# Will this change to a Trainium2 kernel pass its check?

The kernel runs 3 model parts in a row (vith, minicpm2, bitnet) on the 8 cores of one Trainium2 chip. It is written with Tile and Bass and kept as a source tree under src/, which a build step joins into one file. The check builds it, runs it in the instruction-level simulator with the race detector on, and compares the outputs with a reference. The source before the change passes.

## The change

~~~diff
--- a/src/bitnet/norm.py
+++ b/src/bitnet/norm.py
@@ -18,6 +18,6 @@
     hT = k.kept["b.h1T"] = k.sbuf("b.h1T", [128, KT, BATCH])
     yield from rows.turned_norm(k, ("b.ss", "b.hn"), x[:BATCH, :], k.packed["bitnet_g_a"], hT)
     xres = k.kept["b.xres"] = k.sbuf("b.xres", [128, QC])
-    pid = nc.sync.partition_id()
-    nc.sync.dma_start(out=xres[:BATCH, :], in_=x[:BATCH, bass.ds(pid * QC, QC)])
+    pid = nc.scalar.partition_id()
+    nc.scalar.dma_start(out=xres[:BATCH, :], in_=x[:BATCH, bass.ds(pid * QC, QC)])
 
--- a/src/common/down.py
+++ b/src/common/down.py
@@ -1,21 +1,18 @@
 from src.common import transpose
 from src.common.kit import ALU
-from src.common.layer import SHARE, WIDE
 from src.common.weave import Wait
 from src.common.weave_cost import BIG, LANDED, pe
 CHUNKS = ((0, 512), (512, 1024), (1024, 1536))
 def scatter_shares(k, c, g, hid, w):
-    got = k.kept[f"{c.tag}.got{g.tag}"] = k.traffic.receive(g.tag, [[128, 8, SHARE]] * g.n)
+    got = k.kept[f"{c.tag}.got{g.tag}"] = k.traffic.receive(g.tag, [[128, 8, c.e]] * g.n)
     for n, i in enumerate(g.tiles):
-        part = k.sbuf(f"{c.tag}.part{i}", [128, WIDE])
+        part = k.sbuf(f"{c.tag}.part{i}", [128, c.d])
         for b, (lo, hi) in enumerate(CHUNKS):
             hi = min(hi, c.d)
             ps = k.bank(g, [128, hi - lo])
             for m in range(c.tiles):
                 k.nc.tensor.matmul(ps[:], hid[: c.rows, m, 128 * n : 128 * n + 128], w[: c.rows, m, lo:hi], start=m == 0, stop=m == c.tiles - 1)
             transpose.copy(k, "act" if b == 1 else "dve", part[:, lo:hi], ps[:])
-            if b == 0 and c.d < WIDE:
-                transpose.copy(k, "dve", part[:, c.d :], part[:, : WIDE - c.d])
             yield pe(c.tiles, hi - lo)
         x = k.traffic.piece([got[n]])
         x.scatter(got[n][:], part[:], "R (S u) (o f) -> S (o u) R f", o=8)
@@ -23,13 +20,13 @@
     yield Wait(LANDED if g.n == 1 else BIG)
 def sum_shares(k, c, g, x1):
     nc, got = k.nc, k.kept[f"{c.tag}.got{g.tag}"]
-    y = k.kept[f"{c.tag}.y{g.tag}"] = k.sbuf(f"{c.tag}.y{g.tag}", [128, g.n, SHARE])
+    y = k.kept[f"{c.tag}.y{g.tag}"] = k.sbuf(f"{c.tag}.y{g.tag}", [128, g.n, c.e])
     for t in range(g.n):
-        ps = k.bank(g, [128, SHARE])
+        ps = k.bank(g, [128, c.e])
         for r in range(8):
             nc.tensor.matmul(ps[:], k.ident[:], got[t][:, r, :], start=r == 0, stop=r == 7)
         nc.vector.scalar_tensor_tensor(out=y[:, t, :], in0=ps[:], scalar=c.branch, in1=x1[:, t, :], op0=ALU.mult, op1=ALU.add)
-        yield pe(8, SHARE)
+        yield pe(8, c.e)
 def deliver(k, c, g, out):
     whole = k.traffic.whole[c.tag]
     y, lo = k.kept[f"{c.tag}.y{g.tag}"], 128 * g.first
@@ -38,6 +35,6 @@
     for t in range(g.n):
         x.gather(rows[128 * t : 128 * t + 128, :], y[:, t, :], "R (o u) f -> S (R u) (o f)", o=8)
     x.arrive()
-    k.nc.sync.dma_start(out=out[lo : lo + g.tokens, :], in_=rows[:, : c.d])
+    k.nc.sync.dma_start(out=out[lo : lo + g.tokens, :], in_=rows)
     yield 0.0
 
--- a/src/common/exchange.py
+++ b/src/common/exchange.py
@@ -3,7 +3,7 @@
 SEMAPHORES = 30
 SLOTS = {"f": (7680, 6144), "b": (9216, 9216)}
 HELD = {"x": 5120}
-WHOLE = {"v": (512, 1536), "m": (512, 1536)}
+WHOLE = {"v": (512, 1280), "m": (512, 1536)}
 _BYTES = {**{f"{c}{n}": size for c, sizes in SLOTS.items() for n, size in enumerate(sizes)}, **HELD}
 REGIONS = [(f"x.{name}", size, ("end",)) for name, size in _BYTES.items()]
 class Traffic:
--- a/src/common/layer.py
+++ b/src/common/layer.py
@@ -1,6 +1,4 @@
 from dataclasses import dataclass
-WIDE = 1536
-SHARE = WIDE // 8
 @dataclass(frozen=True)
 class Prompt:
     tag: str
--- /dev/null
+++ b/src/common/widen.py
@@ -0,0 +1,34 @@
+from src.common.kit import ALU
+def pieces(narrow, wide):
+    e, w, f, out = narrow // 8, wide // 8, 0, []
+    while f < wide:
+        (to, at), (from_, col) = divmod(f, w), divmod(f % narrow, e)
+        n = min(w - at, e - col)
+        out.append((to, at, from_, col, n))
+        f += n
+    return out
+def groups(narrow, wide):
+    found = {}
+    for to, at, from_, col, n in pieces(narrow, wide):
+        found.setdefault((at, col, n), []).append((to, from_))
+    e, w = narrow // 8, wide // 8
+    cover = [(0, 0, e), (e, 0, w - e)]
+    order = [g for g in cover if g in found] + sorted(g for g in found if g not in cover)
+    assert order[:2] == cover
+    return [(*g, found[g]) for g in order]
+def prepare(k, region, narrow, wide):
+    table = groups(narrow, wide)
+    t = k.sbuf(region, [128, len(table), 128])
+    k.nc.gpsimd.memset(t[:], 0.0)
+    for g, (_, _, _, moves) in enumerate(table):
+        for to, from_ in moves:
+            d = t[:, g, 16 * to : 16 * to + 16]
+            k.nc.gpsimd.affine_select(out=d, in_=d, pattern=[[-1, 16]], compare_op=ALU.not_equal, fill=1.0, base=-16 * from_, channel_multiplier=1)
+    return t, table
+def widen(k, g, moved, rows, out):
+    t, table = moved
+    ps = k.bank(g, [128, out.shape[-1]])
+    for n, (at, col, count, _) in enumerate(table):
+        k.nc.tensor.matmul(ps[:, at : at + count], t[:, n, :], rows[:, col : col + count], start=n < 2, stop=n >= len(table) - 2, skip_group_check=True)
+    k.nc.scalar.copy(out=out, in_=ps[:])
+
--- a/src/minicpm2/enter.py
+++ b/src/minicpm2/enter.py
@@ -1,12 +1,16 @@
-from src.common import down, norms, owner
+from src.common import down, norms, owner, widen
 from src.common.weave import Wait
 from src.common.weave_cost import OUT
 from src.minicpm2.config import CFG, D
 from src.vith.config import CFG as VITH
 def run(k, g):
     owner.blank_mix(k, CFG, g)
-    yield from down.sum_shares(k, VITH, g, k.kept[f"v.x1e{g.tag}"])
+    yield from down.sum_shares(k, VITH, g, k.kept[f"v.x1d{g.tag}"])
+    x = k.kept[f"m.x{g.tag}"] = k.sbuf(f"m.x{g.tag}", [128, g.n, CFG.e])
+    for t in range(g.n):
+        widen.widen(k, g, k.kept["widen"], k.kept[f"v.y{g.tag}"][:, t, :], x[:, t, :])
+        yield 0.6
     yield Wait(OUT)
-    h = yield from norms.own_rms(k, CFG, g, "m.n1", k.kept[f"v.y{g.tag}"], k.own["minicpm2_g_a"], D)
+    h = yield from norms.own_rms(k, CFG, g, "m.n1", x, k.own["minicpm2_g_a"], D)
     owner.gather_turned(k, CFG, g, "h1", h)
 
--- a/src/minicpm2/mid.py
+++ b/src/minicpm2/mid.py
@@ -6,7 +6,7 @@
     yield from k.stream.need("m.wo")
     yield Wait(LANDED)
     mz = owner.turned_mix(k, CFG, g)
-    yield from owner.output_product(k, CFG, g, mz, k.kept["m.wo"], k.kept[f"v.y{g.tag}"])
+    yield from owner.output_product(k, CFG, g, mz, k.kept["m.wo"], k.kept[f"m.x{g.tag}"])
     x1 = k.kept[f"m.x1{g.tag}"]
     yield Wait(OUT)
     h = yield from norms.own_rms(k, CFG, g, "m.n2", x1, k.own["minicpm2_g_m"], D)
--- a/src/minicpm2/plan.py
+++ b/src/minicpm2/plan.py
@@ -1,5 +1,4 @@
 from src.common.group import BULK, FAST
-from src.common.layer import SHARE, WIDE
 from src.minicpm2.config import COLS, D, KT, MINE, MT, WIDTH
 E = D // 8
 BOTH = lambda s: (f"{s}.f", f"{s}.b")
@@ -7,7 +6,7 @@
     t, n = g.tag, g.n
     enter, qkv, att, mid, mlp = ((f"m.{s}.{t}",) for s in ("in", "qkv", "att", "mid", "mlp"))
     return [
-        (f"m.n1s{t}", 2 * n * 4, enter), (f"m.n1j{t}", E * 4, enter), (f"m.n1h{t}", n * E * 2, enter),
+        (f"m.x{t}", n * E * 2, mid), (f"m.n1s{t}", 2 * n * 4, enter), (f"m.n1j{t}", E * 4, enter), (f"m.n1h{t}", n * E * 2, enter),
         (f"m.h1T{t}", KT * n * 32, qkv), (f"m.h1g{t}", 8 * KT * n * 32, qkv),
         *[(f"m.{s}{j}{t}", n * b, qkv) for s, b in (("raw", 256), ("ra", 512), ("rb", 512)) for j in range(2)], (f"m.vT{t}", n * 256, qkv),
         (f"m.negmax{t}", n * MINE * 2, att), (f"m.rs{t}", MINE * 4, att), *[(f"m.p{j}{t}", 4 * MINE * 256, att) for j in range(2)],
@@ -16,8 +15,8 @@
         (f"m.n2s{t}", 2 * n * 4, mid), (f"m.n2j{t}", E * 4, mid), (f"m.n2h{t}", n * E * 2, mid),
         (f"m.h2T{t}", KT * n * 32, mlp), (f"m.h2g{t}", 8 * KT * n * 32, mlp),
         *[(f"m.silu{j}{t}", n * 512, mlp) for j in range(2)], (f"m.hid{t}", MT * n * 256, mlp),
-        *[(f"m.part{i}", WIDE * 2, mlp) for i in g.tiles], *[(f"m.got{i}", 8 * SHARE * 2, mlp) for i in g.tiles],
-        (f"m.y{t}", n * SHARE * 2, (f"out.m{t}", "b.norm") if t == "f" else (f"out.m{t}",)),
+        *[(f"m.part{i}", D * 2, mlp) for i in g.tiles],
+        (f"m.y{t}", n * E * 2, (f"out.m{t}", "b.norm") if t == "f" else (f"out.m{t}",)),
     ]
 REGIONS = [
     *[(f"m.w{n}", KT * c * 2, BOTH("m.qkv")) for n, c in (("q", COLS), ("k", WIDTH), ("v", WIDTH))],
--- a/src/schedule.py
+++ b/src/schedule.py
@@ -7,7 +7,7 @@
 from src.bitnet import plan as b_plan
 from src.bitnet import qkv as b_qkv
 from src.bitnet import weights as b_weights
-from src.common import consts, down, exchange, owner
+from src.common import consts, down, exchange, owner, widen
 from src.common.group import BULK, FAST
 from src.common.weave import weave
 from src.minicpm2 import attention as m_attention
@@ -32,7 +32,7 @@
 PACKED = b_config.PACKED
 OWN_BYTES = 2 * sum(n // 8 for _, n in OWN_ROWS)
 ALWAYS = [("c.ident", 256), ("c.ident32", 512), ("c.ones", 256), ("c.cols", 512), ("c.eps", 32), ("c.masks", 512), ("c.swap", 256),
-          ("c.unit", 512), ("c.own", OWN_BYTES), ("c.packed", 4 * sum(n // 128 for _, n in PACKED))]
+          ("c.unit", 512), ("c.own", OWN_BYTES), ("c.widen", 10 * 256), ("c.packed", 4 * sum(n // 128 for _, n in PACKED))]
 LONG = ["b.turn", "m.turn", "m.q", "m.k", "m.v", "v.mzf", "v.mzb", "v.xresf", "v.xresb", "v.qk", "v.v"]
 FIRST = [("c.cols16", 256), ("c.eighths", OWN_BYTES), ("c.spread", 256), ("c.packed16", 2 * sum(n // 128 for _, n in PACKED))]
 REGIONS = [*[(n, b, ("end",)) for n, b in ALWAYS], *[(n, b, ("prepare",)) for n, b in FIRST], *v_plan.REGIONS, *m_plan.REGIONS, *b_plan.REGIONS, *exchange.REGIONS]
@@ -48,6 +48,7 @@
     for g in (FAST, BULK):
         owner.blank_mix(k, v_config.CFG, g)
     m_qkv.prepare(k)
+    k.kept["widen"] = widen.prepare(k, "c.widen", v_config.D, m_config.D)
     v_start.run(k)
     k.kept["prepare"] = own, columns
 def _prepare(k):
--- a/src/vith/mid.py
+++ b/src/vith/mid.py
@@ -1,6 +1,5 @@
 from src.common import norms, owner
 from src.common.kit import ALU, F32
-from src.common.layer import SHARE, WIDE
 from src.common.weave import Wait
 from src.common.weave_cost import LANDED, OUT
 from src.vith.config import CFG, D
@@ -15,18 +14,6 @@
     yield Wait(OUT)
     h = yield from norms.own_layer_norm(k, CFG, g, "v.n2", x1, sums[:], k.own["vith_g_m"], k.own["vith_b_m"], D)
     owner.gather_turned(k, CFG, g, "h2", h)
-    x1d = k.sbuf(f"v.x1d{g.tag}", [128, g.n, e], F32)
+    x1d = k.kept[f"v.x1d{g.tag}"] = k.sbuf(f"v.x1d{g.tag}", [128, g.n, e], F32)
     nc.vector.tensor_tensor(out=x1d[:], in0=x1[:], in1=k.own["vith_b_down"].unsqueeze(1).to_broadcast([128, g.n, e]), op=ALU.add)
-    x1e = k.kept[f"v.x1e{g.tag}"] = k.sbuf(f"v.x1e{g.tag}", [128, g.n, SHARE], F32)
-    rows = lambda o: slice(16 * o, 16 * o + 16)
-    k.stream.send([x1e, x1d], [(x1e[rows(to), :, at : at + n], x1d[rows(from_), :, col : col + n]) for to, at, from_, col, n in pieces()], ahead=16)
-def pieces():
-    out, e, f = [], D // 8, 0
-    while f < WIDE:
-        to, at = divmod(f, SHARE)
-        from_, col = divmod(f % D, e)
-        n = min(SHARE - at, e - col)
-        out.append((to, at, from_, col, n))
-        f += n
-    return out
 
--- a/src/vith/plan.py
+++ b/src/vith/plan.py
@@ -1,20 +1,19 @@
 from src.common.group import BULK, FAST
-from src.common.layer import SHARE, WIDE
 from src.vith.config import COLS, D, KT, MINE, MT, WIDTH
 E = D // 8
 BOTH = lambda s: (f"{s}.f", f"{s}.b")
 def _group(g):
     t, n = g.tag, g.n
-    att, mid, mlp, end = ((f"{s}.{t}",) for s in ("v.att", "v.mid", "v.mlp", "m.mid"))
+    att, mid, mlp = ((f"{s}.{t}",) for s in ("v.att", "v.mid", "v.mlp"))
     return [
         (f"v.p0{t}", n * 1024, att), (f"v.p1{t}", n * 1024, att), (f"v.negmax{t}", n * MINE * 2, att), (f"v.rs{t}", MINE * 4, att),
         (f"v.mix{t}", n * COLS * 2, mid), (f"v.mixg{t}", n * E * 2, mid), (f"v.mz{t}", n * KT * 96, mid),
         (f"v.x1{t}", n * E * 4, mid), (f"v.sum{t}", n * 4, mid), (f"v.xres{t}", n * E * 4, mid),
         (f"v.n2s{t}", 3 * n * 4, mid), (f"v.n2j{t}", E * 4, mid), (f"v.n2h{t}", n * E * 2, mid),
-        (f"v.x1d{t}", n * E * 4, mlp), (f"v.x1e{t}", n * SHARE * 4, mlp),
+        (f"v.x1d{t}", n * E * 4, (f"m.in.{t}",)),
         (f"v.h2T{t}", KT * n * 32, mlp), (f"v.h2g{t}", 8 * KT * n * 32, mlp), (f"v.hid{t}", MT * n * 256, mlp),
-        *[(f"v.part{i}", WIDE * 2, mlp) for i in g.tiles], *[(f"v.got{i}", 8 * SHARE * 2, mlp) for i in g.tiles],
-        (f"v.y{t}", n * SHARE * 2, (*end, f"out.v{t}")),
+        *[(f"v.part{i}", D * 2, mlp) for i in g.tiles],
+        (f"v.y{t}", n * E * 2, (f"m.in.{t}", f"out.v{t}")),
     ]
 REGIONS = [
     *[(f"v.xt{i}", 2 * D, ("start",)) for i in range(4)], *[(f"v.hn{i}", 2 * D, ("start",)) for i in range(4)],
~~~

## Review

The change takes vith's part tiles and whole buffer from 1536 to 1280 columns, removes the got regions, adds widen.py and moves one bitnet load to the scalar queue. How does exchange.py place the receive slots?

~~~text
$ cat -n src/common/exchange.py | sed -n '1,42p'
1	from contextlib import contextmanager
2	CHIP = [list(range(8))]
3	SEMAPHORES = 30
4	SLOTS = {"f": (7680, 6144), "b": (9216, 9216)}
5	HELD = {"x": 5120}
6	WHOLE = {"v": (512, 1536), "m": (512, 1536)}
7	_BYTES = {**{f"{c}{n}": size for c, sizes in SLOTS.items() for n, size in enumerate(sizes)}, **HELD}
8	REGIONS = [(f"x.{name}", size, ("end",)) for name, size in _BYTES.items()]
9	class Traffic:
10	    def __init__(self, k):
11	        self.taken, self.turn = 0, dict.fromkeys(SLOTS, 1)
12	        self.slots = {name: k.sbuf(f"x.{name}", [128, size // 2]) for name, size in _BYTES.items()}
13	        self.whole = {name: k.nc.dram_tensor(f"{name}_whole", list(shape), k.bf16) for name, shape in WHOLE.items()}
14	        self.outs = [*(t[:] for t in self.slots.values()), *(t[:, :] for t in self.whole.values())]
15	    def receive(self, chain, shapes):
16	        self.turn[chain] = turn = 1 - self.turn[chain]
17	        views, at = [], 0
18	        for shape in shapes:
19	            n = 1
20	            for m in shape[1:]:
21	                n *= m
22	            view = self.slots[f"{chain}{turn}"][:, at : at + n]
23	            views.append(view if len(shape) == 2 else view.rearrange("p (a b) -> p a b", a=shape[1]))
24	            at += (n + 15) // 16 * 16
25	        return views
26	    def piece(self, outs):
27	        self.taken += 1
28	        return Piece(self.handle, self.handle.sems[self.taken - 1], list(outs))
29	class Piece:
30	    def __init__(self, handle, sem, outs):
31	        self.handle, self.sem, self.outs, self.due = handle, sem, outs, 0
32	    def gather(self, out, in_, pattern, **sizes):
33	        self.due += self.handle.remote_dma_broadcast_einops(out, in_, remote_sem=self.sem, repeat=pattern, sizes=sizes or None)
34	    def scatter(self, out, in_, pattern, **sizes):
35	        self.due += self.handle.remote_dma_broadcast_einops(out, in_, remote_sem=self.sem, rearrange=pattern, sizes=sizes or None)
36	    def arrive(self):
37	        self.handle.wait_inc(self.sem, self.due, acquire=self.outs)
38	@contextmanager
39	def traffic(k):
40	    k.traffic = Traffic(k)
41	    with k.tc.collective(replica_groups=CHIP, shared_outs=k.traffic.outs, sems=SEMAPHORES) as k.traffic.handle:
42	        yield
~~~

How does group.py hand out banks?

~~~text
$ cat -n src/common/group.py | sed -n '1,21p'
1	from dataclasses import dataclass
2	@dataclass(frozen=True)
3	class Group:
4	    tag: str
5	    tiles: tuple
6	    banks: tuple
7	    @property
8	    def n(self):
9	        return len(self.tiles)
10	    @property
11	    def first(self):
12	        return self.tiles[0]
13	    @property
14	    def tokens(self):
15	        return 128 * len(self.tiles)
16	    @property
17	    def own(self):
18	        return 16 * len(self.tiles)
19	ALL = Group("a", (0, 1, 2, 3), (0, 1, 2, 3, 4, 5, 6, 7))
20	FAST = Group("f", (0,), (0, 1, 2))
21	BULK = Group("b", (1, 2, 3), (3, 4, 5, 6, 7))
~~~

group.py gave fast banks 0 to 2 and bulk 3 to 7. The widen product sets start on two column ranges of one bank, then accumulates over both. Which lines of docs state what start clears in PSUM, and what a second start in the same bank does to earlier columns?

~~~text
$ grep -rnE 'start=|skip_group_check|zero region|pending|accumulat' docs
(library or docs, not printed)
~~~

The docs grep pointed to docs/trainium-docs/memories/02-psum.md line 13 and 06-advanced-details.md line 154: a start clears written bits over a whole bank for the quadrants written. Does the PSUM page state what the simulator does for a second start in the bank?

~~~text
$ grep -rnE 'start=|zero region|simulat|interp|first_mm|has_written' docs/trainium-docs/memories/02-psum.md
(library or docs, not printed)
~~~

The PSUM page lines 156 to 173 gave the rule: while two groups are open in one bank and quadrant, the second one's start clears the first one's bits there, and in the simulator no message says so if skip_group_check is set. Hazards: that clear, arena room, scatter alignment. What do lines 124 to 175 state exactly?

~~~text
$ cat -n docs/trainium-docs/memories/02-psum.md | sed -n '124,175p'
(library or docs, not printed)
~~~

Lines 156 to 173 settle that, with the group check skipped, a group's start that clears the bits of another group still adding gives wrong numbers, not an error. Hazards still open: arena room, sending of 160-wide shares, scalar queue. What does down.py do in lines 1 to 42?

~~~text
$ cat -n src/common/down.py | sed -n '1,42p'
1	from src.common import transpose
2	from src.common.kit import ALU
3	from src.common.layer import SHARE, WIDE
4	from src.common.weave import Wait
5	from src.common.weave_cost import BIG, LANDED, pe
6	CHUNKS = ((0, 512), (512, 1024), (1024, 1536))
7	def scatter_shares(k, c, g, hid, w):
8	    got = k.kept[f"{c.tag}.got{g.tag}"] = k.traffic.receive(g.tag, [[128, 8, SHARE]] * g.n)
9	    for n, i in enumerate(g.tiles):
10	        part = k.sbuf(f"{c.tag}.part{i}", [128, WIDE])
11	        for b, (lo, hi) in enumerate(CHUNKS):
12	            hi = min(hi, c.d)
13	            ps = k.bank(g, [128, hi - lo])
14	            for m in range(c.tiles):
15	                k.nc.tensor.matmul(ps[:], hid[: c.rows, m, 128 * n : 128 * n + 128], w[: c.rows, m, lo:hi], start=m == 0, stop=m == c.tiles - 1)
16	            transpose.copy(k, "act" if b == 1 else "dve", part[:, lo:hi], ps[:])
17	            if b == 0 and c.d < WIDE:
18	                transpose.copy(k, "dve", part[:, c.d :], part[:, : WIDE - c.d])
19	            yield pe(c.tiles, hi - lo)
20	        x = k.traffic.piece([got[n]])
21	        x.scatter(got[n][:], part[:], "R (S u) (o f) -> S (o u) R f", o=8)
22	        x.arrive()
23	    yield Wait(LANDED if g.n == 1 else BIG)
24	def sum_shares(k, c, g, x1):
25	    nc, got = k.nc, k.kept[f"{c.tag}.got{g.tag}"]
26	    y = k.kept[f"{c.tag}.y{g.tag}"] = k.sbuf(f"{c.tag}.y{g.tag}", [128, g.n, SHARE])
27	    for t in range(g.n):
28	        ps = k.bank(g, [128, SHARE])
29	        for r in range(8):
30	            nc.tensor.matmul(ps[:], k.ident[:], got[t][:, r, :], start=r == 0, stop=r == 7)
31	        nc.vector.scalar_tensor_tensor(out=y[:, t, :], in0=ps[:], scalar=c.branch, in1=x1[:, t, :], op0=ALU.mult, op1=ALU.add)
32	        yield pe(8, SHARE)
33	def deliver(k, c, g, out):
34	    whole = k.traffic.whole[c.tag]
35	    y, lo = k.kept[f"{c.tag}.y{g.tag}"], 128 * g.first
36	    rows = whole[lo : lo + g.tokens, :]
37	    x = k.traffic.piece([rows])
38	    for t in range(g.n):
39	        x.gather(rows[128 * t : 128 * t + 128, :], y[:, t, :], "R (o u) f -> S (R u) (o f)", o=8)
40	    x.arrive()
41	    k.nc.sync.dma_start(out=out[lo : lo + g.tokens, :], in_=rows[:, : c.d])
42	    yield 0.0
~~~

The widen result is consumed by own_rms and by output_product in owner.py. How does owner.py use the residual tile, and over which widths, in lines 1 to 43?

~~~text
$ cat -n src/common/owner.py | sed -n '1,43p'
1	from src.common.kit import ALU, F32
2	from src.common.weave_cost import pe
3	def blank_mix(k, c, g):
4	    t = k.kept[f"{c.tag}.mz{g.tag}"] = k.sbuf(f"{c.tag}.mz{g.tag}", [128, c.kt, g.n, 48])
5	    k.nc.gpsimd.memset(t[:], 0.0)
6	def turn(k, c, out, rows):
7	    k.nc.vector.transpose(out=out.rearrange("p (l b) u -> p b l u", l=2), in_=rows.rearrange("p (e b) -> p b e", b=c.nb))
8	def send_mix(k, c, g, mix):
9	    [mixg] = k.traffic.receive(g.tag, [[128, g.n, c.e]])
10	    k.kept[f"{c.tag}.mixg{g.tag}"] = mixg
11	    x = k.traffic.piece([mixg])
12	    x.scatter(mixg[:], mix[:], "R (S u) i f -> S (R u) i f")
13	    x.arrive()
14	def turned_mix(k, c, g):
15	    mz, mixg = k.kept[f"{c.tag}.mz{g.tag}"], k.kept[f"{c.tag}.mixg{g.tag}"]
16	    for t in range(g.n):
17	        turn(k, c, mz[:, :, t, 16:32], mixg[:, t, :])
18	    return mz
19	def output_product(k, c, g, mz, w, residual, sums=None):
20	    nc = k.nc
21	    x1 = k.kept[f"{c.tag}.x1{g.tag}"] = k.sbuf(f"{c.tag}.x1{g.tag}", [128, g.n, c.e], F32)
22	    for t in range(g.n):
23	        ps = k.bank(g, [128, c.e])
24	        for f in range(c.kt):
25	            for half in range(2):
26	                for j in range(4):
27	                    at = c.e * (2 * j + half)
28	                    first, last = f == half == 0, f == c.kt - 1 and half == 1
29	                    nc.tensor.matmul(ps[32 * j : 32 * j + 32, :], mz[:, f, t, 16 - 16 * half : 48 - 16 * half], w[:, f, at : at + c.e], start=first, stop=last)
30	        kw = {} if sums is None else {"accum_out": sums[:, t : t + 1]}
31	        nc.vector.scalar_tensor_tensor(out=x1[:, t, :], in0=ps[:], scalar=c.branch, in1=residual[:, t, :], op0=ALU.mult, op1=ALU.add, **kw)
32	        yield pe(8 * c.kt, 40)
33	def gather_turned(k, c, g, name, h):
34	    hT = k.sbuf(f"{c.tag}.{name}T{g.tag}", [128, c.kt, g.n, 16])
35	    for t in range(g.n):
36	        turn(k, c, hT[:, :, t, :], h[:, t, :])
37	    [out] = k.traffic.receive(g.tag, [[128, 8, c.kt * g.own]])
38	    k.kept[f"{c.tag}.{name}g{g.tag}"] = out
39	    x = k.traffic.piece([out])
40	    x.gather(out[:], hT[:].rearrange("p f i u -> p (f i u)"), "R p c -> S p R c")
41	    x.arrive()
42	def tokens(g, gathered, f):
43	    return gathered[:, :, g.own * f : g.own * f + g.own]
~~~

Widths and the count of matmuls in the widen table depend on the two model widths. Which D does src/vith/config.py set for the narrow side?

~~~text
$ cat -n src/vith/config.py | sed -n '1,19p'
1	from src.common.layer import Prompt
2	D, HEADS, WIDTH, HIDDEN = 1280, 16, 80, 5120
3	KT = D // 128
4	MINE = HEADS // 8
5	COLS = MINE * WIDTH
6	MT = HIDDEN // 8 // 128
7	SCALE = 0.111803399
8	AUG = 96
9	CFG = Prompt("v", D, 128, MT, 1.0)
10	EIGHT = ("core_a", "core_b", "hbm")
11	SHARDS = {
12	    "vith_w_q": (None, EIGHT), "vith_w_k": (None, EIGHT), "vith_w_v": (None, EIGHT),
13	    "vith_b_q": (EIGHT,), "vith_b_k": (EIGHT,), "vith_b_v": (EIGHT,),
14	    "vith_w_up": (None, EIGHT), "vith_b_up": (EIGHT,), "vith_w_down": (EIGHT, None),
15	}
16	PACKED = [("vith_g_a", D), ("vith_b_a", D)]
17	HEAD_COLUMNS = [("vith_b_q", COLS, WIDTH), ("vith_b_k", COLS, WIDTH)]
18	COLUMNS = [("vith_b_up", HIDDEN // 8, 128)]
19	OWN_ROWS = [("vith_b_o", D), ("vith_b_down", D), ("vith_g_m", D), ("vith_b_m", D)]
~~~

Which D does src/minicpm2/config.py set for the wide side, so that the ten blocks of the widen table can be worked out?

~~~text
$ cat -n src/minicpm2/config.py | sed -n '1,16p'
1	from src.common.layer import Prompt
2	D, HEADS, WIDTH, HIDDEN = 1536, 24, 64, 3840
3	KT = D // 128
4	MINE = 3
5	COLS = MINE * WIDTH
6	MT, ROWS = 4, 120
7	SCALE, BRANCH = 0.125, 0.194
8	AUG = 64
9	CFG = Prompt("m", D, ROWS, MT, BRANCH)
10	EIGHT = ("core_a", "core_b", "hbm")
11	SHARDS = {
12	    "minicpm2_w_q": (None, EIGHT), "minicpm2_w_k": (None, EIGHT), "minicpm2_w_v": (None, EIGHT),
13	    "minicpm2_w_gate": (None, EIGHT), "minicpm2_w_up": (None, EIGHT), "minicpm2_w_down": (EIGHT, None),
14	}
15	COLUMNS = []
16	OWN_ROWS = [("minicpm2_g_a", D), ("minicpm2_g_m", D)]
~~~

Bank and sbuf dtypes are set in kit.py. Does k.sbuf give bf16 by default, and does k.bank rotate within the group's own banks only?

~~~text
$ cat -n src/common/kit.py | sed -n '1,15p'
1	from concourse import mybir
2	BF16, F32 = mybir.dt.bfloat16, mybir.dt.float32
3	ACT, ALU, AXIS = mybir.ActivationFunctionType, mybir.AluOpType, mybir.AxisListType
4	class Kit:
5	    bf16 = BF16
6	    def __init__(self, tc, ins, outs, arena, banks):
7	        self.tc, self.nc, self.ins, self.outs = tc, tc.nc, ins, outs
8	        self.arena, self.banks = arena, banks
9	        self.kept = {}
10	        self.turn = {}
11	    def sbuf(self, region, shape, dtype=BF16):
12	        return self.arena.tile(region, shape, dtype)
13	    def bank(self, g, shape, dtype=F32):
14	        at = self.turn[g.tag] = (self.turn.get(g.tag, -1) + 1) % len(g.banks)
15	        return self.banks.tile(g.banks[at], shape, dtype)
~~~

Sizes: D is 1280 and 1536, so blocks are 160 and 192 wide; k.bank stays in its group. The arena room stays open. The row view of the residual lies in mid.py. How does v.mid take v.x1d and what does it send, in src/vith/mid.py lines 1 to 31?

~~~text
$ cat -n src/vith/mid.py | sed -n '1,31p'
1	from src.common import norms, owner
2	from src.common.kit import ALU, F32
3	from src.common.layer import SHARE, WIDE
4	from src.common.weave import Wait
5	from src.common.weave_cost import LANDED, OUT
6	from src.vith.config import CFG, D
7	def run(k, g):
8	    nc, e = k.nc, CFG.e
9	    yield from k.stream.need("v.wo", "v.xresf", "m.turn")
10	    yield Wait(LANDED)
11	    mz = owner.turned_mix(k, CFG, g)
12	    sums = k.sbuf(f"v.sum{g.tag}", [128, g.n], F32)
13	    yield from owner.output_product(k, CFG, g, mz, k.kept["v.wo"], k.kept[f"v.xres{g.tag}"], sums[:])
14	    x1 = k.kept[f"v.x1{g.tag}"]
15	    yield Wait(OUT)
16	    h = yield from norms.own_layer_norm(k, CFG, g, "v.n2", x1, sums[:], k.own["vith_g_m"], k.own["vith_b_m"], D)
17	    owner.gather_turned(k, CFG, g, "h2", h)
18	    x1d = k.sbuf(f"v.x1d{g.tag}", [128, g.n, e], F32)
19	    nc.vector.tensor_tensor(out=x1d[:], in0=x1[:], in1=k.own["vith_b_down"].unsqueeze(1).to_broadcast([128, g.n, e]), op=ALU.add)
20	    x1e = k.kept[f"v.x1e{g.tag}"] = k.sbuf(f"v.x1e{g.tag}", [128, g.n, SHARE], F32)
21	    rows = lambda o: slice(16 * o, 16 * o + 16)
22	    k.stream.send([x1e, x1d], [(x1e[rows(to), :, at : at + n], x1d[rows(from_), :, col : col + n]) for to, at, from_, col, n in pieces()], ahead=16)
23	def pieces():
24	    out, e, f = [], D // 8, 0
25	    while f < WIDE:
26	        to, at = divmod(f, SHARE)
27	        from_, col = divmod(f % D, e)
28	        n = min(SHARE - at, e - col)
29	        out.append((to, at, from_, col, n))
30	        f += n
31	    return out
~~~

mid.py's pieces match widen.py's moves. Arena room and the scatter's alignment remain open.

## Verdict

1. The change sums 1280 columns (160 per block) and lets widen.py rebuild 1536 (192 per block) with ten selector products in one bank. Before, down.py line 18 repeated columns and mid.py line 22 sent pieces of x1d into x1e.
2. The table starts with (0,0,160), for blocks 0 and 5, then (160,0,32); n < 2 gives both start=True. Output covers all partitions in one bank (192 float32 columns, 768 bytes).
3. The PSUM page, lines 156 to 173: the second start clears the written bits of the whole bank. After it, bits stand for columns 160 to 191.
4. (0,32,128), for blocks 1 and 6, then overwrites columns 0 to 127 on all partitions with zeros for blocks 0 and 5. (32,0,160), for block 4, overwrites 128 to 159 likewise. Blocks 0 and 5 lose their first 160 columns, so minicpm2 columns 0 to 159 and 960 to 1119 become zero. skip_group_check silences the error; own_rms and mid.py's residual read this x.
5. Receive slots: 3*8*160*2 = 7680 bytes within 9216; fast 2560 within 6144. c.widen: 10*128*2 = 2560, as reserved. Banks rotate inside the group (kit.py line 14).
6. Open: arena room, 320-byte scatter rows, scalar's partition_id; none was closed, all weigh less than step 4.

Forecast: wrong values.

## The check

~~~text
tile_stack_vith_minicpm2_bitnet.py: 43 modules, 1398 lines
Relative error of output 0 in the simulator: 3.725e-03
Relative error of output 1 in the simulator: 4.627e-01
Relative error of output 2 in the simulator: 6.154e-01
E   AssertionError: relative error 4.626638e-01 > 2e-2 in output 1
E   assert 0.4626638090085485 < 0.02
1 failed
~~~

## Finding the cause

Outputs 1 and 2 are wrong (4.627e-01, 6.154e-01) and output 0 is right (3.725e-03), so the sums are sound up to widen. What do the three errors become when the second start is gone from the widen loop?

The message names output 1, with relative error 4.627e-01 against 2e-2; output 0, the 1280-column result, is right, so the fault lies after sum_shares. The change's matmul line in src/common/widen.py passes start=n < 2. The product with n == 0 writes columns 0 to 159 of the bank; the one with n == 1 writes 160 to 191, and its start clears the written bits of the whole bank, columns 0 to 159 included. The third product then overwrites columns 0 to 127 with zeros outside blocks 1 and 6, and (32, 0, 160) overwrites 128 to 159. Blocks 0 and 5 lose 160 columns each, in every token. skip_group_check=True lets this pass without a message. Output 2 takes its input from minicpm2 and inherits the error.

~~~diff
--- a/src/common/widen.py
+++ b/src/common/widen.py
@@ -29,6 +29,6 @@
     t, table = moved
     ps = k.bank(g, [128, out.shape[-1]])
     for n, (at, col, count, _) in enumerate(table):
-        k.nc.tensor.matmul(ps[:, at : at + count], t[:, n, :], rows[:, col : col + count], start=n < 2, stop=n >= len(table) - 2, skip_group_check=True)
+        k.nc.tensor.matmul(ps[:, at : at + count], t[:, n, :], rows[:, col : col + count], start=n == 0, stop=n == len(table) - 1, skip_group_check=True)
     k.nc.scalar.copy(out=out, in_=ps[:])
 
~~~

The check will likely pass: the first product alone clears the bank, the second finds columns 160 to 191 clear and overwrites them, and the other eight add. Output 0 should stay at 3.725e-03, and outputs 1 and 2 should fall below 2e-2.

~~~text
tile_stack_vith_minicpm2_bitnet.py: 43 modules, 1398 lines
Relative error of output 0 in the simulator: 3.725e-03
Relative error of output 1 in the simulator: 4.157e-03
Relative error of output 2 in the simulator: 7.280e-03
1 passed
~~~

## Why

In src/common/widen.py ten products build one PSUM tile on all partitions; the change gave start=True to the first two (columns 0 to 159, then 160 to 191). By 02-psum.md, on trn2 start=True clears the written bits of the whole 2 KiB bank on the quadrants written, and start=False replaces data whose bit is clear. Later products thus put zeros over the first one's values in blocks 0 and 5. With start only on the first and stop only on the last product, errors of outputs 1 and 2 fell from 4.627e-01 and 6.154e-01 to 4.157e-03 and 7.280e-03; the runs do not separate the two flags. What failed was a start between a column range's first product and a later one meant to add to it, on the same bank and quadrants; what held had no such start.

Read before the verdict: src/common/exchange.py:1-42, src/common/group.py:1-21, docs/trainium-docs/memories/02-psum.md:124-175, src/common/down.py:1-42, src/common/owner.py:1-43, src/vith/config.py:1-19, src/minicpm2/config.py:1-16, src/common/kit.py:1-15, src/vith/mid.py:1-31.
